# Will this change to a Trainium2 kernel pass its check?

The kernel runs 3 model parts in a row (tinyllama, hgrn, minicpm2) on the 8 cores of one Trainium2 chip. It is written with Tile and Bass and kept as a source tree under src/, which a build step joins into one file. The check builds it, runs it in the instruction-level simulator with the race detector on, and compares the outputs with a reference. The source before the change passes.

## The change

~~~diff
--- a/src/common/residual.py
+++ b/src/common/residual.py
@@ -34,10 +34,12 @@
         nc.scalar.copy(own[:, g, :], ps[:])
     every = cx[DRAM + name + chunk.name]
     cx.exchange.send_to_rank0(name + chunk.name, every[:, :, :], lambda r: [every[r]], [own[:].rearrange("p g c -> p (g c)")])
+    yield
     out = out[chunk.lo : chunk.lo + chunk.n].rearrange("(g p) (r c) -> g r p c", p=rows, r=owners)
     src = every[:, :, :].rearrange("r p (g c) -> g r p c", g=groups)
     for arm in cx.tc.SwitchCoreId([mybir.EngineType.SP], n=128):
         if arm.logical % 8 == 0:
             for g in range(groups):
                 nc.sync.dma_start(out=out[g], in_=src[g, :owners])
+    yield
 
--- a/src/hgrn/finish.py
+++ b/src/hgrn/finish.py
@@ -17,6 +17,5 @@
     norm.square_sums(cx, sq[:], 1, x3[0:24, 48:50].bitcast(F32), (7,))
     cx.exchange.send_words("x3", cx["x3_all"], x3)
 def store(cx, chunk, bank):
-    residual.store(cx, "y1", cx["y1"][:, :, chunk.lo : chunk.lo + chunk.n], chunk, cx.outs[1], OWNERS, (bank,))
-    yield
+    yield from residual.store(cx, "y1", cx["y1"][:, :, chunk.lo : chunk.lo + chunk.n], chunk, cx.outs[1], OWNERS, (bank,))
 
--- a/src/schedule.py
+++ b/src/schedule.py
@@ -125,13 +125,15 @@
     go(scale, scored, mix.run(cx))
     some(body, 2)
     go(project3.run(cx))
-    go(body, finish2.reduce(cx, A, A, 1), finish2.store(cx, A, 2))
+    go(body, finish2.reduce(cx, A, A, 1))
     matmul.keep_warm(cx, 1024, 3)
     raised = mlp3.up(cx)
     cx.stream.hold(some(raised, 1))
     cx.stream.feed("wd3")
-    go(raised, mlp3.down(cx))
-    last = finish3.run(cx)
+    go(finish2.store(cx, A, 2), raised, mlp3.down(cx))
+    last, store = finish3.run(cx), finish2.store(cx, B, 2)
     some(last, 1)
-    go(finish2.reduce(cx, BODY, BODY, 3), finish2.store(cx, B, 2), last)
+    go(finish2.reduce(cx, BODY, BODY, 3))
+    some(store, 1)
+    go(last, store)
 
--- a/src/tinyllama/finish.py
+++ b/src/tinyllama/finish.py
@@ -11,6 +11,5 @@
     residual.send_sums(cx, chunk, "y0g")
     yield
 def store(cx, chunk, bank):
-    residual.store(cx, "y0", cx["y0" + chunk.name], chunk, cx.outs[0], 8, (bank,))
-    yield
+    yield from residual.store(cx, "y0", cx["y0" + chunk.name], chunk, cx.outs[0], 8, (bank,))
 
~~~

## Review

The diff turns residual.store into a generator with two yields and splits it across go and some calls in src/schedule.py. This look at src/schedule.py, the file of the third hunk, asks where go and some come from.

~~~text
$ cat -n src/schedule.py | sed -n '1,60p'
1	from concourse import bass, mybir
2	from src.common import arena, consts, matmul, vectors
3	from src.common.chunks import A, B, BODY, TAIL
4	from src.common.ctx import BF16, F32, Ctx
5	from src.common.exchange import Exchange
6	from src.common.stream import Stream
7	from src.common.weave import run as go, some
8	from src.tinyllama import plan as p1, inputs, qkv as qkv1, attention, project as project1, mlp as mlp1, finish as finish1
9	from src.hgrn import plan as p2, gates, scan, project as project2, mlp as mlp2, finish as finish2
10	from src.minicpm2 import plan as p3, cache, qkv as qkv3, scores, mix, project as project3, mlp as mlp3, finish as finish3
11	LOADS = p1.LOADS + p2.LOADS + p3.LOADS
12	BUFFERS = consts.BUFFERS + p1.BUFFERS + p2.BUFFERS + p3.BUFFERS + [b for load in LOADS for b in load.buffers()]
13	EXCHANGES = p1.EXCHANGES | p2.EXCHANGES | p3.EXCHANGES
14	GROUPS = (
15	    ("mixA", "mixB", "xg1A", "xg1B", "xg1 sums A", "xg1 sums B"),
16	    ("part1A", "y0gA", "y0g sums A"),
17	    ("zA", "part1B", "xg2A", "xg2 sums A", "y0gB", "y0g sums B"),
18	    ("zT", "xg2T", "xg2 sums T", "zD", "y0A", "part2T", "x3", "xg2D", "xg2 sums D", "part2A", "y0B"),
19	    ("m", "x4", "part2D", "y1A", "y2", "y1B"),
20	)
21	ORDERED = {getattr(mybir.EngineType, e) for e in ("PE", "Activation", "DVE", "Pool", "SP")}
22	ANY = tuple(range(7))
23	def run(tc, ins, outs):
24	    places = arena.solve(BUFFERS)
25	    with tc.tile_pool(name="arena", bufs=1) as sbuf, tc.psum_pool(name="banks", bufs=1) as psum:
26	        cx = Ctx(tc, dict(ins), outs, sbuf, psum, places)
27	        owned = bass.ds((cx.pid % 6) * 256, 256)
28	        for name in ("hgrn_w_o", "minicpm2_w_o"):
29	            cx.ins[name + "_own"] = cx.ins[name][:, owned]
30	        cx.stream = Stream(cx, LOADS)
31	        with tc.manual_schedule(engines=ORDERED):
32	            start(cx)
33	            minicpm2(cx, *hgrn(cx, tinyllama(cx)))
34	            cx.exchange.finish()
35	def start(cx):
36	    consts.warm(cx)
37	    consts.identity(cx, "ident", BF16)
38	    consts.identity(cx, "ident32", F32)
39	    inputs.load_angles(cx)
40	    inputs.load(cx)
41	    cx.stream.feed("wo1")
42	    cx.stream.feed("wgu1", count=10)
43	    inputs.load_own(cx)
44	    vectors.load(cx)
45	    cx.stream.feed("wgu1")
46	    cx.exchange = Exchange(cx, [[(name, EXCHANGES[name]) for name in group] for group in GROUPS])
47	def tinyllama(cx):
48	    qkv1.run(cx)
49	    consts.build(cx)
50	    attention.run(cx, {1: lambda: attention.send(cx, A), 2: lambda: attention.send(cx, B)})
51	    vectors.turn(cx)
52	    gates.prepare(cx)
53	    p1.join_ends(cx)
54	    first, second = project1.run(cx, A, 0), project1.run(cx, B, 1)
55	    some(first, 1)
56	    some(second, 1)
57	    go(first, second)
58	    up, scale = mlp1.up_by_rows(cx, A), mlp1.row(cx, A)
59	    cx.stream.hold(some(up, 1))
60	    cx.stream.feed("wd1", "wg2", "wp2", "wgu2", "k_past")
~~~

Lines 14-20 of src/schedule.py list exchange names in groups, the last being m, x4, part2D, y1A, y2, y1B; go and some come from src.common.weave, still unread. This look at src/common/exchange.py, imported at line 5, asks what send_to_rank0 counts and waits on, and whether the group order binds the sends.

~~~text
$ cat -n src/common/exchange.py | sed -n '1,80p'
1	from concourse import mybir
2	from concourse.replica_groups import get_cc_xor_peer_info
3	from src.common.ctx import F32
4	GROUPS = [list(range(8))]
5	ARMS = 256
6	FROM_ALL = "recv3"
7	DRAM = "dram"
8	SLOTS = 64
9	ROWS = "R p f -> S p R f"
10	class Exchange:
11	    def __init__(self, cx, groups):
12	        self.cx, self.groups, self.at, self.todo, self.unread = cx, groups, -1, [], {}
13	        self._open_next()
14	    def _open_next(self):
15	        self.at += 1
16	        if self.at == len(self.groups):
17	            return
18	        cx, group = self.cx, self.groups[self.at]
19	        self.todo = [name for name, _ in group]
20	        self._settle()
21	        landing = [self._landing(*tile) for _, tiles in group for tile in tiles]
22	        slots = SLOTS if self.at == 0 else 2 * len(landing)
23	        self.opening = cx.tc.collective(replica_groups=GROUPS, shared_outs=landing, sems=slots, stream=f"group{self.at % 2}")
24	        self.cc = self.opening.__enter__()
25	        self.free = list(self.cc.sems)
26	    def _landing(self, buffer, chunk, shape, dtype):
27	        cx = self.cx
28	        if buffer != DRAM:
29	            tile = cx.tile(buffer, shape, dtype, chunk)
30	            if buffer == FROM_ALL:
31	                cx.nc.gpsimd.memset(tile[:], 0.0)
32	            return tile[:]
33	        cx.live[DRAM + chunk] = cx.nc.dram_tensor(f"landing_{chunk}", list(shape), dtype)
34	        return cx[DRAM + chunk][:, :, :]
35	    def _sent(self, name):
36	        assert self.todo.pop(0) == name, name
37	        if not self.todo:
38	            self.opening.__exit__(None, None, None)
39	            self._open_next()
40	    def _settle(self, loose=2):
41	        for key in list(self.unread)[: max(len(self.unread) - loose, 0)]:
42	            cc, slot, count, sources = self.unread.pop(key)
43	            cc.wait_inc(slot, count, acquire_for_writing=sources, block_collective=True)
44	    def finish(self):
45	        self._settle(0)
46	    def send(self, name, parts, form="repeat"):
47	        assert self.todo[0] == name, (self.todo, name)
48	        self._settle(3)
49	        cc, arrived, read = self.cc, self.free.pop(), self.free.pop()
50	        total = 0
51	        for dst, src, pattern in parts:
52	            total += cc.remote_dma_broadcast_einops(dst, src, remote_sem=arrived, local_sem=read, **{form: pattern})
53	        cc.wait_inc(arrived, total, acquire=[dst for dst, _, _ in parts])
54	        count = len(parts) * self.cx.nc.gpsimd.remote_dma_broadcast_local_sem_inc
55	        self.unread[name] = (cc, read, count, [src for _, src, _ in parts])
56	        self._sent(name)
57	    def send_192(self, name, full, half, sent_full, sent_half):
58	        self.send(name, [(full, sent_full, ROWS), (half[0:64, 1:9], sent_half, ROWS), (half[64:128, 0:8], sent_half, ROWS)])
59	    def send_words(self, name, dst, src):
60	        self.send(name, [(dst[:].bitcast(F32), src[:].bitcast(F32), ROWS)])
61	    def send_to_rank0(self, name, dst, slot, src):
62	        assert self.todo[0] == name, (self.todo, name)
63	        cx, cc, arrived = self.cx, self.cc, self.free.pop()
64	        for arm in cx.tc.SwitchCoreId([mybir.EngineType.Pool], n=ARMS):
65	            rank = arm.logical % 8
66	            peer = _route(arm, rank, 0)
67	            for to, what in zip(slot(rank), src):
68	                cc.remote_dma(to, what, remote_sem=arrived, pid=peer.peer_pid, routing_id=peer.peer_routing_id, dma_engine_mask=peer.peer_dma_mask)
69	            if rank == 0:
70	                engines = len(src) * sum(bin(_route(arm, r, 0).peer_dma_mask).count("1") for r in range(8))
71	                cc.wait_inc(arrived, engines, acquire=[dst])
72	        self._sent(name)
73	def _route(arm, sender, receiver):
74	    return get_cc_xor_peer_info(arm.logical - arm.logical % 8 + sender, sender ^ receiver, node_id_4=arm.node_id_4)
~~~

Lines 46-47 and 61-62 of exchange.py assert that each name is the head of todo, so the group order binds; lines 61-71 pop one semaphore, send in SwitchCoreId arms for Pool, and on rank 0 call wait_inc with acquire=[dst] and without block_collective. This look at src/schedule.py, around the third hunk, asks how the changed lines sit before and after each other.

~~~text
$ cat -n src/schedule.py | sed -n '84,142p'
84	    go(gates.run(cx, A, (0, 1, 2, 3, 4)), scan.run(cx, A, [A]))
85	    down, projected = mlp1.down(cx, B, ANY), project2.run(cx, A, A, 6)
86	    go(down)
87	    turning = cache.turn(cx, lambda: cx.spare)
88	    cx.spare = (2, 3)
89	    some(turning, 6)
90	    go(projected)
91	    summed, up, scale = finish1.reduce(cx, B, 6), mlp2.up(cx, A, A, (0, 1, 4, 5), early=1), mlp2.row(cx, A)
92	    some(summed, 1)
93	    some(scale, 1)
94	    some(up, 1)
95	    go(summed, scale)
96	    some(up, 1)
97	    gated = gates.run(cx, B, (0, 1, 2, 3, 4))
98	    cx.stream.hold(some(gated, 1))
99	    cx.stream.feed("wd2", "wq3")
100	    go(gated)
101	    sent = scan.run(cx, B, [TAIL, BODY])
102	    some(sent, 1)
103	    qkv3.prepare(cx)
104	    some(up, 2)
105	    projected, down = project2.run(cx, TAIL, B, 6), mlp2.down(cx, A, ANY)
106	    some(projected, 2)
107	    go(projected, sent, up, finish1.store(cx, A, 5))
108	    tail = mlp2.few(cx, TAIL, TAIL, mlp2.row(cx, TAIL), (0, 1))
109	    cx.stream.hold(some(tail, 1))
110	    cx.stream.feed("v_past", "wp3")
111	    go(tail, turning, finish2.reduce(cx, TAIL, TAIL, 6))
112	    projected = project2.run(cx, BODY, B, 5)
113	    some(projected, 1)
114	    return projected, down
115	def minicpm2(cx, projected, down):
116	    body = (unit for stage in (mlp2.up(cx, BODY, BODY, (4, 5, 6), early=2), mlp2.down(cx, BODY, (4, 5, 6))) for unit in stage)
117	    scale, asking, scored = mlp2.row(cx, BODY), qkv3.run(cx), scores.run(cx)
118	    go(projected)
119	    cx.stream.hold(some(asking, 1))
120	    cx.stream.feed("wgu3")
121	    go(down, finish1.store(cx, B, 2), asking)
122	    some(scored, 1)
123	    some(scale, 1)
124	    some(body, 2)
125	    go(scale, scored, mix.run(cx))
126	    some(body, 2)
127	    go(project3.run(cx))
128	    go(body, finish2.reduce(cx, A, A, 1), finish2.store(cx, A, 2))
129	    matmul.keep_warm(cx, 1024, 3)
130	    raised = mlp3.up(cx)
131	    cx.stream.hold(some(raised, 1))
132	    cx.stream.feed("wd3")
133	    go(raised, mlp3.down(cx))
134	    last = finish3.run(cx)
135	    some(last, 1)
136	    go(finish2.reduce(cx, BODY, BODY, 3), finish2.store(cx, B, 2), last)
~~~

The same third hunk calls go and some, which src/schedule.py line 7 imports from src.common.weave. This look greps src/common/weave.py for every line to ask in which order go takes its generators and whether it interleaves them.

~~~text
$ grep -rnE . src/common/weave.py
1:def run(*stages):
2:    for stage in stages:
3:        for _ in stage:
4:            pass
5:def some(stage, units):
6:    out = None
7:    for _ in range(units):
8:        out = next(stage, None)
9:    return out
~~~

weave.py lines 1-9 show that run drains its generators one after another, with no interleaving, so line 136 ran the B store before the rest of last. This look at src/common/residual.py, the first hunk's file, asks which tiles, banks and engines store uses before and after the new yield.

~~~text
$ cat -n src/common/residual.py | sed -n '1,46p'
1	from concourse import mybir
2	from src.common import vectors
3	from src.common.ctx import ACT, ALU, BF16, F32
4	from src.common.exchange import DRAM, ROWS
5	def reduce_received(cx, received, residual, out, ring):
6	    nc, n = cx.nc, received.shape[2]
7	    ps = cx.bank([128, n], F32, ring)
8	    for r in range(8):
9	        nc.tensor.matmul(ps[:], lhsT=cx["ident"][:], rhs=received[:, r, :], start=r == 0, stop=r == 7)
10	    nc.vector.tensor_tensor(out=out, in0=ps[:].rearrange("p (m t) -> p m t", m=2), in1=residual, op=ALU.add)
11	def gather_with_gain(cx, chunk, x, gain, name):
12	    n = chunk.n
13	    sent = cx.tile(name, [128, 2, n], BF16)
14	    g = vectors.columns(cx, gain, 2).unsqueeze(2).to_broadcast([128, 2, n])
15	    cx.nc.vector.tensor_tensor(out=sent[:], in0=x, in1=g, op=ALU.mult)
16	    every = cx[name + "_all" + chunk.name]
17	    cx.exchange.send(name + chunk.name, [(every[:], sent[:].rearrange("p m t -> p (m t)"), ROWS)])
18	def send_sums(cx, chunk, name):
19	    nc, n, sq = cx.nc, chunk.n, cx["sq" + name + chunk.name]
20	    ps = cx.bank([1, n], F32, (7,))
21	    for m in range(2):
22	        nc.tensor.matmul(ps[:], lhsT=cx["ones"][:], rhs=sq[:, m, :], start=m == 0, stop=m == 1)
23	    sums = cx.tile("sums", [1, n], F32)
24	    nc.vector.tensor_copy(sums[:], ps[:])
25	    cx.exchange.send(f"{name} sums {chunk.name}", [(cx["sums_all" + name + chunk.name][:], sums[:], "R p f -> S (R p) f")])
26	def store(cx, name, cols, chunk, out, owners, ring):
27	    nc, groups = cx.nc, chunk.groups
28	    rows = chunk.n // groups
29	    own = cx.tile("y_own", [rows, groups, 256], BF16)
30	    for g in range(groups):
31	        ps = cx.bank([rows, 256], BF16, ring)
32	        for m in range(2):
33	            nc.tensor.transpose(ps[:, m * 128 : (m + 1) * 128], cols[:, m, g * rows : (g + 1) * rows], cx["ident"][:])
34	        nc.scalar.copy(own[:, g, :], ps[:])
35	    every = cx[DRAM + name + chunk.name]
36	    cx.exchange.send_to_rank0(name + chunk.name, every[:, :, :], lambda r: [every[r]], [own[:].rearrange("p g c -> p (g c)")])
37	    out = out[chunk.lo : chunk.lo + chunk.n].rearrange("(g p) (r c) -> g r p c", p=rows, r=owners)
38	    src = every[:, :, :].rearrange("r p (g c) -> g r p c", g=groups)
39	    for arm in cx.tc.SwitchCoreId([mybir.EngineType.SP], n=128):
40	        if arm.logical % 8 == 0:
41	            for g in range(groups):
42	                nc.sync.dma_start(out=out[g], in_=src[g, :owners])
~~~

Line 130 of src/schedule.py makes raised from mlp3.up and line 131 takes one unit, ahead of the moved A store with bank 2. This look at src/minicpm2/mlp.py, the module behind mlp3, asks which banks and tiles the first unit of up holds across its yield.

~~~text
$ cat -n src/minicpm2/mlp.py | sed -n '1,50p'
1	from src.common import transpose
2	from src.common.ctx import ACT, ALU, BF16, F32
3	from src.minicpm2.config import DEPTH, HIDDEN, KT, SEQS
4	from src.minicpm2.qkv import gained
5	def up(cx):
6	    nc = cx.nc
7	    h, scale = gained(cx, cx["x4_all"], "minicpm2_g_m", "h4")
8	    gate, lift = (cx.bank([SEQS, HIDDEN], F32, (n,)) for n in (4, 5))
9	    for k in range(KT):
10	        for ps, at in ((gate, 0), (lift, HIDDEN)):
11	            last = nc.tensor.matmul(ps[:], lhsT=h[:, k // 2, k % 2, :], rhs=cx.stream.ktile("wgu3", k)[:, at : at + HIDDEN], start=k == 0, stop=k == KT - 1)
12	        yield last
13	    side, hid = cx.tile("side3", [SEQS, HIDDEN], BF16), cx.tile("hid3", [SEQS, HIDDEN], BF16)
14	    nc.scalar.activation(out=side[:], in_=gate[:], func=ACT.Silu, scale=scale[:])
15	    nc.vector.scalar_tensor_tensor(out=hid[:], in0=lift[:], scalar=scale[:], in1=side[:], op0=ALU.mult, op1=ALU.mult)
16	    ps = cx.bank([120, 4, SEQS], BF16, (6,))
17	    for k in range(4):
18	        transpose.to_bank(cx, ps[:, k, :], [(0, hid[:, k * 120 : k * 120 + 120])])
19	    nc.vector.tensor_copy(cx.tile("hidT3", [120, 4, SEQS], BF16)[:], ps[:])
20	    yield
21	def down(cx):
22	    nc, hid = cx.nc, cx["hidT3"]
23	    ps = cx.bank([128, 384], F32, (0,))
24	    nc.vector.memset(ps[:], 0.0)
25	    for i in range(4):
26	        for k in range(4):
27	            nc.tensor.matmul(ps[32 * i : 32 * i + SEQS, :], lhsT=hid[:, k, :], rhs=cx.stream.ktile("wd3", k)[:, i * 384 : i * 384 + 384], start=k == 0, stop=k == 3)
28	    nc.scalar.mul(cx.tile("part3", [128, 384], BF16)[:], ps[:], DEPTH)
29	    yield
~~~

Lines 134-136 of src/schedule.py step finish3.run once, then reduce BODY, store B and the rest of last. This look at src/minicpm2/finish.py, the module behind finish3, asks where y2 is sent, and which banks and tiles each unit of run uses.

~~~text
$ cat -n src/minicpm2/finish.py | sed -n '1,40p'
1	from src.common.ctx import BF16, F32
2	from src.minicpm2.config import KT, SEQS
3	def run(cx):
4	    nc, x = cx.nc, cx["x4_all"]
5	    recv = cx["recv3"]
6	    groups = [slice(32 * i, 32 * i + SEQS) for i in range(4)]
7	    cx.exchange.send_to_rank0("y2", recv[:], lambda r: [recv[rows, r] for rows in groups], [cx["part3"][rows] for rows in groups])
8	    yield
9	    ps = cx.bank([128, 384], F32, (1,))
10	    def add(r):
11	        nc.tensor.matmul(ps[:], lhsT=cx["ident"][:], rhs=recv[:, r, :], start=r == 0, stop=r == 7)
12	    add(0)
13	    for k in range(KT):
14	        i, at = k // 3, (k % 3) * 128
15	        lhsT = x[:, k // 2, (k % 2) * 24 : (k % 2) * 24 + 24]
16	        nc.tensor.matmul(ps[32 * i : 32 * i + SEQS, at : at + 128], lhsT=lhsT, rhs=cx["ident"][:], start=False, stop=False)
17	    for r in range(1, 8):
18	        add(r)
19	    y = cx.tile("y2", [128, 384], BF16)
20	    nc.vector.tensor_copy(y[:], ps[:])
21	    for i in range(4):
22	        nc.sync.dma_start(out=cx.outs[2][:, i * 384 : i * 384 + 384], in_=y[32 * i : 32 * i + SEQS, :])
23	    yield
~~~

The A store now runs after mlp3.up made h4 and took banks 4 and 5, and store allocates y_own at residual.py line 29 and writes it at line 34. This look greps src for y_own, h4, y1, the part3 and hid3 tiles, DRAM y1 and callers of residual.store, asking until when the tiles are kept.

~~~text
$ grep -rnE 'y_own|"h4"|"side3"|"hid3"|"hidT3"|"part3"|"y1"|"y2"|"recv3"|FROM_ALL|residual\.store|finish[12]\.store|"wd3"|"wgu3"|def gained|"m3"|"part2D"|"x4"' src
src/minicpm2/mlp.py:7:    h, scale = gained(cx, cx["x4_all"], "minicpm2_g_m", "h4")
src/minicpm2/mlp.py:11:            last = nc.tensor.matmul(ps[:], lhsT=h[:, k // 2, k % 2, :], rhs=cx.stream.ktile("wgu3", k)[:, at : at + HIDDEN], start=k == 0, stop=k == KT - 1)
src/minicpm2/mlp.py:13:    side, hid = cx.tile("side3", [SEQS, HIDDEN], BF16), cx.tile("hid3", [SEQS, HIDDEN], BF16)
src/minicpm2/mlp.py:19:    nc.vector.tensor_copy(cx.tile("hidT3", [120, 4, SEQS], BF16)[:], ps[:])
src/minicpm2/mlp.py:22:    nc, hid = cx.nc, cx["hidT3"]
src/minicpm2/mlp.py:27:            nc.tensor.matmul(ps[32 * i : 32 * i + SEQS, :], lhsT=hid[:, k, :], rhs=cx.stream.ktile("wd3", k)[:, i * 384 : i * 384 + 384], start=k == 0, stop=k == 3)
src/minicpm2/mlp.py:28:    nc.scalar.mul(cx.tile("part3", [128, 384], BF16)[:], ps[:], DEPTH)
src/minicpm2/project.py:7:    nc, y = cx.nc, cx["y1"]
src/minicpm2/project.py:13:    xn, x4 = cx.tile("xn3", [128, 2, SEQS], F32), cx["x4"]
src/minicpm2/project.py:20:    cx.exchange.send_words("x4", cx["x4_all"], x4)
src/minicpm2/plan.py:13:    ("xn3", 192, "proj3", "proj3"), ("sq3", 96, "proj3", "proj3"), ("x4", 100, "up2", "fin3"), ("x4_all", 832, "tail", "fin3"),
src/minicpm2/plan.py:14:    ("h4", KT * 24 * 2, "up3", "up3"), ("side3", 960, "up3", "up3"), ("hid3", 960, "up3", "up3"), ("hidT3", 192, "up3", "up3"),
src/minicpm2/plan.py:15:    ("part3", 768, "up3", "fin3"), ("y2", 768, "fin3", "fin3"), ("recv3", 6144, "tail", "fin3"),
src/minicpm2/plan.py:33:    Load("wgu3", "qkv3", "up3", by_ktiles(KT, 960, 1, lambda ins: [(0, ins["minicpm2_w_gate"]), (480, ins["minicpm2_w_up"])])),
src/minicpm2/plan.py:34:    Load("wd3", "qkv3", "up3", [([120, 4, 1536], _down)]),
src/minicpm2/plan.py:38:    "x4": [("x4_all", "", [128, 8, 50], BF16)],
src/minicpm2/plan.py:39:    "y2": [("recv3", "", [128, 8, 384], BF16)],
src/minicpm2/finish.py:5:    recv = cx["recv3"]
src/minicpm2/finish.py:7:    cx.exchange.send_to_rank0("y2", recv[:], lambda r: [recv[rows, r] for rows in groups], [cx["part3"][rows] for rows in groups])
src/minicpm2/finish.py:19:    y = cx.tile("y2", [128, 384], BF16)
src/minicpm2/qkv.py:10:    for name, n in (("x3", 50), ("x4", 50), ("new_v", 64), ("p_new", ROWS)):
src/minicpm2/qkv.py:16:def gained(cx, gathered, gain, name):
src/schedule.py:19:    ("m", "x4", "part2D", "y1A", "y2", "y1B"),
src/schedule.py:107:    go(projected, sent, up, finish1.store(cx, A, 5))
src/schedule.py:120:    cx.stream.feed("wgu3")
src/schedule.py:121:    go(down, finish1.store(cx, B, 2), asking)
src/schedule.py:128:    go(body, finish2.reduce(cx, A, A, 1), finish2.store(cx, A, 2))
src/schedule.py:132:    cx.stream.feed("wd3")
src/schedule.py:136:    go(finish2.reduce(cx, BODY, BODY, 3), finish2.store(cx, B, 2), last)
src/common/consts.py:21:    ("y_own", 1024, "up2", LAST, 2),
src/common/exchange.py:6:FROM_ALL = "recv3"
src/common/exchange.py:30:            if buffer == FROM_ALL:
src/common/residual.py:29:    own = cx.tile("y_own", [rows, groups, 256], BF16)
src/tinyllama/finish.py:14:    residual.store(cx, "y0", cx["y0" + chunk.name], chunk, cx.outs[0], 8, (bank,))
src/hgrn/gates.py:4:COLUMNS = {"f0": 0, "u0": 256, "f1u1": 128, "y0": 448, "y1": 512}
src/hgrn/gates.py:26:    glu.silu_scaled(cx, ps["y1"][64:128], row[64:128], sides[1][:])
src/hgrn/plan.py:13:    ("part2A", 6144, "up2", "up3"), ("part2T", 768, "up2", "up3"), ("part2D", 5376, "up2", "up3"), ("recv2A", 6144, "gatesB", "proj3"), ("recv2T", 768, "gatesB", "proj3"), ("recv2D", 5376, "tail", "up3"),
src/hgrn/plan.py:14:    ("y1", 1536, "up2", "fin3"), ("x3", 100, "up2", "up3"), ("x3_all", 832, "gatesB", "qkv3"),
src/hgrn/plan.py:42:EXCHANGES |= {"y1" + c.name: [("dram", "y1" + c.name, [8, c.n // c.groups, c.groups * 256], BF16)] for c in (A, B)}
src/hgrn/finish.py:6:    y = cx.live.get("y1") or cx.tile("y1", [128, 2, 384], BF16)
(41 lines in all)
~~~

consts.py line 21 gives y_own two slots until LAST, and hgrn/plan.py line 14 keeps y1 until fin3, so neither ends before the moved stores; mlp.py line 7 takes scale from gained. This look at src/minicpm2/qkv.py, where the grep shows gained at line 16, asks where gained takes scale from.

~~~text
$ cat -n src/minicpm2/qkv.py | sed -n '1,40p'
1	from src.common import norm, transpose, vectors
2	from src.common.ctx import ALU, BF16, F32
3	from src.minicpm2.config import D, GROUP, KT, OWNERS, ROWS, SEQS
4	def prepare(cx):
5	    nc = cx.nc
6	    a = cx.tile("angles3", [SEQS, 2, 32], BF16)
7	    for i, name in enumerate(("minicpm2_cos", "minicpm2_sin")):
8	        nc.scalar.dma_start(out=a[:, i, :], in_=cx.ins[name][0].partition_broadcast(SEQS))
9	    nc.gpsimd.memset(cx.tile("qz", [128, 940], BF16)[:], 0.0)
10	    for name, n in (("x3", 50), ("x4", 50), ("new_v", 64), ("p_new", ROWS)):
11	        nc.gpsimd.memset(cx.tile(name, [128, n], BF16)[:], 0.0)
12	    own = cx.tile("own3", [ROWS, SEQS], BF16)
13	    nc.gpsimd.memset(own[:], 1.0)
14	    for base, step in ((0, 1), (GROUP - 1, -1)):
15	        nc.gpsimd.affine_select(out=own[:], in_=own[:], compare_op=ALU.is_ge, fill=0.0, base=base, pattern=[[-GROUP * step, SEQS]], channel_multiplier=step)
16	def gained(cx, gathered, gain, name):
17	    h = cx.tile(name, [128, OWNERS, 2, SEQS], BF16)
18	    at = vectors.ROWS[gain]
19	    g = cx["vec"][:, at : at + KT].rearrange("p (c m) -> p c m", m=2).unsqueeze(3).to_broadcast([128, OWNERS, 2, SEQS])
20	    x = gathered[:, :OWNERS, 0:48].rearrange("p c (m t) -> p c m t", m=2)
21	    cx.nc.vector.tensor_tensor(out=h[:], in0=x, in1=g, op=ALU.mult)
22	    sums = norm.total(cx, gathered[0:SEQS, :OWNERS, 48:50].bitcast(F32))
23	    return h, norm.scale_columns(cx, sums[:], D)
24	def run(cx):
25	    nc = cx.nc
26	    h, scale = gained(cx, cx["x3_all"], "minicpm2_g_a", "h3")
27	    ps = cx.bank([SEQS, 320], F32, (0,))
28	    for k in range(KT):
29	        last = nc.tensor.matmul(ps[:], lhsT=h[:, k // 2, k % 2, :], rhs=cx.stream.ktile("wq3", k), start=k == 0, stop=k == KT - 1)
30	    flat = cx.tile("flat3", [SEQS, 5, 2, 32], F32)
31	    nc.vector.tensor_scalar(out=flat[:], in0=ps[:].rearrange("t (h s e) -> t h s e", s=2, e=32), scalar1=scale[:], scalar2=None, op0=ALU.mult)
32	    nc.gpsimd.tensor_copy(cx["new_v"][:SEQS], flat[:, 4].rearrange("t s e -> t (s e)"))
33	    turned = _rotate(cx, flat)
34	    yield last
35	    _place(cx, turned)
36	def _rotate(cx, flat):
37	    nc, a = cx.nc, cx["angles3"]
38	    cos, sin = (a[:, i, :].unsqueeze(1).to_broadcast([SEQS, 8, 32]) for i in range(2))
39	    out = cx.tile("turned3", [SEQS, 4, 2, 32], BF16)
40	    heads = flat[:, 0:4].rearrange("t h s e -> t (h s) e")
~~~

residual.py lines 29-34 call cx.tile and cx.bank for y_own and the bank ring; cx is the Ctx of src/common/ctx.py (schedule.py lines 4 and 26). This look there asks how a tile or bank is allocated.

~~~text
$ cat -n src/common/ctx.py | sed -n '1,70p'
1	from concourse import mybir
2	BF16, F32, I32 = mybir.dt.bfloat16, mybir.dt.float32, mybir.dt.int32
3	ALU, ACT = mybir.AluOpType, mybir.ActivationFunctionType
4	BANK = 2048
5	class Ctx:
6	    def __init__(self, tc, ins, outs, sbuf, psum, places):
7	        self.tc, self.nc, self.ins, self.outs = tc, tc.nc, ins, outs
8	        self.sbuf, self.psum, self.places = sbuf, psum, places
9	        self.live, self.turns = {}, {}
10	        self.pid = self.nc.sync.partition_id()
11	    def tile(self, name, shape, dtype, chunk=""):
12	        place = name + chunk if name + chunk in self.places else name
13	        offset, step, slots = self.places[place]
14	        turn = self.turns.get(place, 0)
15	        self.turns[place] = turn + 1
16	        size = 2 if dtype == BF16 else 4
17	        for n in shape[1:]:
18	            size *= n
19	        assert size <= step, f"{name}: {size} bytes in a buffer of {step}"
20	        t = self.sbuf.tile(list(shape), dtype, offset=offset + (turn % slots) * step, name=f"{name}{turn}")
21	        self.live[name + chunk] = t
22	        return t
23	    def __getitem__(self, name):
24	        return self.live[name]
25	    def bank(self, shape, dtype, ring):
26	        turn = self.turns.get(ring, 0)
27	        self.turns[ring] = turn + 1
28	        return self.psum.tile(list(shape), dtype, offset=ring[turn % len(ring)] * BANK, name=f"bank{ring[turn % len(ring)]}")
~~~

hgrn/finish.py line 6 takes y1 from cx.live, and the second hunk changes store in that file. This look at the whole of it asks where store calls residual.store.

~~~text
$ cat -n src/hgrn/finish.py | sed -n '1,24p'
1	from src.common import norm, residual
2	from src.common.chunks import TAIL, within
3	from src.common.ctx import ACT, BF16, F32
4	from src.hgrn.config import OWNERS
5	def reduce(cx, part, whole, bank):
6	    y = cx.live.get("y1") or cx.tile("y1", [128, 2, 384], BF16)
7	    old = cx["xn2" + whole.name][:, :, within(part, whole)]
8	    residual.reduce_received(cx, cx["recv2" + part.name], old, y[:, :, part.lo : part.lo + part.n], (bank,))
9	    if part is TAIL:
10	        _send_tail(cx, y[:, :, part.lo : part.lo + part.n])
11	    yield
12	def _send_tail(cx, y):
13	    nc = cx.nc
14	    x3, sq = cx["x3"], cx.tile("sq", [128, 2, 24], BF16)
15	    nc.vector.tensor_copy(x3[:, 0:48].rearrange("p (m t) -> p m t", m=2), y)
16	    nc.scalar.activation(out=sq[:], in_=y, func=ACT.Square)
17	    norm.square_sums(cx, sq[:], 1, x3[0:24, 48:50].bitcast(F32), (7,))
18	    cx.exchange.send_words("x3", cx["x3_all"], x3)
19	def store(cx, chunk, bank):
20	    residual.store(cx, "y1", cx["y1"][:, :, chunk.lo : chunk.lo + chunk.n], chunk, cx.outs[1], OWNERS, (bank,))
21	    yield
~~~

ctx.py lines 25-28 place a bank by its ring and that ring's turn, and qkv.py lines 22-23 leave sums and scale to norm.total and norm.scale_columns; scale is live across the moved A store. This grep of src/common/norm.py asks whether they lie in bank 2 or allocate a tile that store needs.

~~~text
$ grep -rnE 'cx\.bank|cx\.tile|def |return' src/common/norm.py
4:def scale_columns(cx, sums, dim):
6:    mean = cx.tile("tiny", shape, F32)
8:    return rsqrt(cx, mean)
9:def rsqrt(cx, x):
11:    guess, y0 = cx.tile("tiny", shape, I32), cx.tile("tiny", shape, I32)
16:        square, rest, better = (cx.tile("tiny", shape, F32) for _ in range(3))
21:    return better
22:def row_broadcast(cx, scale, name, ring, chunk=""):
24:    ps = cx.bank([128, n * rows], F32, ring)
28:    out = cx.tile(name, [128, n * rows], F32, chunk)
30:    return out
31:def gathered_row(cx, sums, groups, dim, name, ring, chunk):
34:    ps = cx.bank([rows, groups], F32, ring)
41:def square_sums(cx, squares, groups, out, ring):
44:    ps = cx.bank([rows, groups], F32, ring)
49:def total(cx, parts):
50:    out = cx.tile("tiny", [parts.shape[0], parts.shape[2]], F32)
52:    return out
~~~

The grep of norm.py showed total and scale_columns allocating tiny tiles, with no bank call in lines 4-21 or 49-52; keep_warm was not shown, so its use of bank 3 is only likely. The hazards to weigh are send order, bank 2, y_own and y1 lifetimes, and the SP and Pool order. Which result does the check give?

## Verdict

1. The change moves the y1A store behind the first unit of mlp3.up, sends y1B before the rest of finish3, and issues the y1B output DMA last. weave.py lines 1-9 drain generators in sequence.
2. Send order: exchange.py line 62 demands y1A, y2, y1B (schedule.py line 19). y1A still precedes some(last, 1), which sends y2 (minicpm2/finish.py line 7), and some(store, 1) sends y1B afterwards.
3. PSUM: mlp3.up holds banks 4 and 5 across its yield (mlp.py line 8); store uses bank 2, down bank 0, finish3 bank 1, reduce BODY bank 3. norm.total and scale_columns take no bank. No slot cycle is seen; keep_warm was not read.
4. SBUF: y_own has two slots until LAST (consts.py line 21), y1 lasts to fin3 (hgrn/plan.py line 14), and h4, side3 and hid3 lie in up3, so lifetimes overlap and placement likely separates them. y_own turns keep their order.
5. Generators: the listings show two residual.store callers (src/tinyllama/finish.py line 14, src/hgrn/finish.py line 20), and both become yield from.
6. The heaviest risk is y1B's DMA read after other work: the wait with acquire (exchange.py line 71) still precedes it, SP now does the y2 DMAs first, and these read the y2 tile, not the y1B landing. Tile's handling of the SP arm and of collective exit was not read and stays open, likely harmless. The kernel likely passes.

Forecast: passes.

## The check

~~~text
tile_stack_tinyllama_hgrn_minicpm2.py: 41 modules, 1428 lines
Relative error of output 0 in the simulator: 4.647e-03
Relative error of output 1 in the simulator: 6.338e-03
Relative error of output 2 in the simulator: 6.594e-03
1 passed
~~~

## What the pass rests on

The check passed, with the relative errors of outputs 0, 1 and 2 at 4.647e-03, 6.338e-03 and 6.594e-03. The moved A store uses bank 2 while mlp3.up keeps banks 4 and 5. This look in lib/concourse asks how a pool tile at an offset that a live tile holds is allocated and when that tile is released.

~~~text
$ grep -rnE 'offset.*(overlap|release|slot)|waiting for tile slot|def release|def tile\(|manual_schedule|last use|implicit.*release|deadlocked' lib/concourse
(library or docs, not printed)
~~~

The grep pointed to lib/concourse/tile_rust.pyi, with tile at lines 111 and 220, release at 174 and manual_schedule at 667, but did not show the rule itself. This look at lines 105 to 184 there asks what is said of offset and of when an overlapped tile frees its slot.

~~~text
$ cat -n lib/concourse/tile_rust.pyi | sed -n '105,184p'
(library or docs, not printed)
~~~

The same grep pointed to manual_schedule at line 667 of lib/concourse/tile_rust.pyi, which schedule.py line 31 enters with the five ORDERED engines. This look at lines 660 to 715 asks whether it keeps program order on each engine, so that a store stuck on a slot would also hold back later PE work.

~~~text
$ cat -n lib/concourse/tile_rust.pyi | sed -n '660,715p'
(library or docs, not printed)
~~~

The stub lines showed that tile takes an offset and that manual_schedule takes a set of engines, but did not state the slot rule or the engine order. This grep of docs asks what a new tile at the offset of an older one waits for, and in what order scheduled engines issue.

~~~text
$ grep -rnE 'offset=|manual_schedule|[Rr]eleased? (after|when|once|by)|last (read|access|use)r?' docs
(library or docs, not printed)
~~~

The grep pointed to docs/trainium-docs/programming-models/02-tile.md lines 48-65 and 184. They showed that SBUF and PSUM tiles with offsets may overlap, with waits added by Tile, and that inside a manual_schedule region a listed engine issues in written order. This look at lines 46 to 68 asks what a later access to the older tile does: a cycle, or a read of overwritten bytes.

~~~text
$ cat -n docs/trainium-docs/programming-models/02-tile.md | sed -n '46,68p'
(library or docs, not printed)
~~~

Lines 46-65 of 02-tile.md answered in part: among tiles placed with offset=, the first write to one is held until those written before it on the same bytes have been used for the last time, so a later reader of the older tile keeps it open. In mlp.py, gate keeps bank 4 until line 14. Does the build find a cycle when the moved A store takes bank 4 in place of bank 2?

The moved A store is safe because its bank 2 is neither bank 4 nor bank 5, in which gate and lift stay open across the first yield of mlp3.up. With bank 4, the first transpose of the store on PE waits until gate has had its last use, the activation at mlp.py line 14. That use needs the gate matmuls of the later units, which PE issues after the transposes in written order. Tile's scheduler should find this cycle at the build and stop with a deadlock.

~~~diff
--- a/src/schedule.py
+++ b/src/schedule.py
@@ -130,7 +130,7 @@
     raised = mlp3.up(cx)
     cx.stream.hold(some(raised, 1))
     cx.stream.feed("wd3")
-    go(finish2.store(cx, A, 2), raised, mlp3.down(cx))
+    go(finish2.store(cx, A, 4), raised, mlp3.down(cx))
     last, store = finish3.run(cx), finish2.store(cx, B, 2)
     some(last, 1)
     go(finish2.reduce(cx, BODY, BODY, 3))
~~~

A deadlock in Tile's scheduler at the build is likely: the store's tile in bank 4 should wait for the slot of gate, whose remaining matmuls stand behind the store's transposes on PE. The simulator likely never starts.

~~~text
tile_stack_tinyllama_hgrn_minicpm2.py: 41 modules, 1428 lines
E   concourse.bass_interp.DeadlockException: Deadlock detected!
E   Tile bank4_4290 (needed by I-4291, InstMatmult from src/common/residual.py:33) is waiting for a slot of tag 'offset=8192 bytes=2048 bufs=1 align_bytes=32' of pool 'banks' (bufs=1); all of that tag's slots are held by bank4_4280.
E   If the tiles on a line above must be live at the same time, raise bufs= for their tag or give some of them another tag.
E   If tiles on the same bytes must be live at the same time, give one of them other bytes, for example with offset= or a larger ring window.
Core 0 deadlocked waiting for tile slot bank4_4290 (space=PSUM, bytes=262144, tag=Some("offset=8192 bytes=2048 bufs=1 align_bytes=32_banks_98")) in I-4291
(cores stuck: [0]; every core's waits and its program are in check.log)
1 failed
~~~

## Why

The changed kernel passed as forecast. In src/schedule.py the A store now runs after the first unit of mlp3.up, whose gate and lift (src/minicpm2/mlp.py line 8) still have matmuls to come in PSUM banks 4 and 5; the store transposes into bank 2. With only that bank changed to 4, the build failed: Tile's scheduler reported the store's bank4_4290 (src/common/residual.py line 33) waiting for a slot held by bank4_4280, likely gate. In the written PE order, gate's remaining matmuls stand behind that transpose. The run isolates only the bank; send order and the later y1B output DMA were not tested separately. To carry away: the A store held in bank 2 both before mlp3.up and between its first and later units, but failed in bank 4 between those units.

Read before the verdict: src/schedule.py:1-60, src/common/exchange.py:1-80, src/schedule.py:84-142, src/common/residual.py:1-46, src/minicpm2/mlp.py:1-50, src/minicpm2/finish.py:1-40, src/minicpm2/qkv.py:1-40, src/common/ctx.py:1-70, src/hgrn/finish.py:1-24.
